# Will this change to a Trainium2 kernel pass its check?

The kernel runs 3 model parts in a row (nemotron, olmoe, olmo) on the 8 cores of one Trainium2 chip. It is written with Tile and Bass and kept as a source tree under src/, which a build step joins into one file. The check builds it, runs it in the instruction-level simulator with the race detector on, and compares the outputs with a reference. The source before the change passes.

## The change

~~~diff
--- a/src/common/norms.py
+++ b/src/common/norms.py
@@ -1,6 +1,8 @@
 from src.common.types import ACT
-def rsqrt(p, out, total, scale, eps):
+def rsqrt(p, out, total, scale, eps, last=None):
     n = out.shape[0]
     p.nc.scalar.activation(out, total, ACT.Ln, scale=scale, bias=p.arena[eps][:n])
-    p.nc.scalar.activation(out, out, ACT.Exp, scale=-0.5)
+    ins = p.nc.scalar.activation(out, out, ACT.Exp, scale=-0.5)
+    if last:
+        last(ins)
 
--- /dev/null
+++ b/src/common/pipeline.py
@@ -0,0 +1,30 @@
+class Engines:
+    def __init__(self, tc):
+        nc = tc.nc
+        self.of = {name: tc.alloc_semaphore("pipe_" + name) for name in ("pe", "dve", "act")}
+        self.queue = {"pe": nc.tensor, "dve": nc.vector, "act": nc.scalar}
+class Pipeline:
+    def __init__(self, p, name):
+        self.tc, self.engines, self.name = p.tc, p.engines, name
+    def __enter__(self):
+        self.done, self.count = {}, dict.fromkeys(self.engines.of, 0)
+        self.guard = self.tc.tile_critical(name=self.name, done=self.done)
+        self.guard.__enter__()
+        return self
+    def __exit__(self, *args):
+        return self.guard.__exit__(*args)
+    def signal(self, engine, ins):
+        ins.then_inc(self.engines.of[engine], 1)
+        self.count[engine] += 1
+        return self.count[engine]
+    def wait(self, engine, on, count):
+        self.engines.queue[engine].wait_ge(self.engines.of[on], count)
+    def uses(self, engine, *tiles, count=None):
+        key = (self.engines.of[engine], count or self.count[engine])
+        self.done.setdefault(key, []).extend(tiles)
+    def chain(self, nc, out, pairs):
+        pairs = list(pairs)
+        for i, (lhsT, rhs) in enumerate(pairs):
+            ins = nc.tensor.matmul(out, lhsT, rhs, start=i == 0, stop=i == len(pairs) - 1)
+        return self.signal("pe", ins)
+
--- a/src/common/program.py
+++ b/src/common/program.py
@@ -10,5 +10,6 @@
     filler: object
     gains: object
     exchange: object
+    engines: object
     cols: object = None
 
--- a/src/olmoe/experts.py
+++ b/src/olmoe/experts.py
@@ -1,36 +1,49 @@
 from src.common import exchange, matmul, norms
+from src.common.pipeline import Pipeline
 from src.common.types import ACT, ALU, F32, P
 from src.olmoe import config as c
-def statistics(p, lane, bank):
-    nc, a, n = p.nc, p.arena, lane.n
-    ps = a.psum(bank, (P, n), F32, "ss2")
-    nc.tensor.matmul(ps[:], a["ones32"][:8, :], a[lane("e_st2all")][:], start=True, stop=True)
-    r = a[lane("e_r2")]
-    norms.rsqrt(p, r[:, 0], ps[:], 1.0 / c.D, c.EPS)
-    nc.vector.tensor_tensor(r[:, 1:], a["e_gateb"][:, :, lane.cols], r[:, 0:1].to_broadcast((P, c.EXPERTS, n)), ALU.mult)
-    a.release(lane("e_st2"), lane("e_st2all"))
-    a.release("e_gateb")
-def up(p, lane, e, banks):
-    nc, a, w = p.nc, p.arena, p.stream
+def up(p, lane, stat_bank, banks):
+    nc, a, w, n = p.nc, p.arena, p.stream, lane.n
+    wide = (P, c.FT, n)
     x = a[lane("e_ugall")][:].rearrange("p r (i t) -> p (r i) t", i=c.TILES)
-    both = []
-    for k, n in enumerate(("gate", "up")):
-        ps = a.psum(banks[k], (P, c.FT, lane.n), F32, n)
-        for f in range(c.FT):
-            matmul.chain(nc, ps[:, f], ((w[f"e_{n}{e}"](j, P * f), x[:, j]) for j in range(c.CH)))
-        both.append(ps)
-    if e == c.EXPERTS - 1:
-        a.release(lane("e_ug"), lane("e_ugall"))
-    return both
-def hidden(p, lane, e, both):
-    nc, a, wide = p.nc, p.arena, (P, c.FT, lane.n)
-    t, r = a[lane(f"e_t{e % 2}")], a[lane("e_r2")]
-    nc.vector.tensor_tensor(t[:, 0], both[0][:], r[:, 0:1].to_broadcast(wide), ALU.mult)
-    nc.scalar.activation(t[:, 0], t[:, 0], ACT.Silu)
-    nc.vector.tensor_tensor(t[:, 1], both[1][:], r[:, 1 + e : 2 + e].to_broadcast(wide), ALU.mult)
-    nc.vector.tensor_tensor(a[lane("e_hid")][:, c.FT * e : c.FT * (e + 1)], t[:, 0], t[:, 1], ALU.mult)
-    if e == c.EXPERTS - 1:
-        a.release(lane("e_t0"), lane("e_t1"), lane("e_r2"))
+    st, r, hid = a[lane("e_st2all")], a[lane("e_r2")], a[lane("e_hid")]
+    temps, gates, ones = [a[lane(f"e_t{k}")] for k in range(2)], a["e_gateb"], a["ones32"]
+    sums = [a.psum(b, wide, F32, "expert") for b in banks]
+    ss = a.psum(stat_bank, (P, n), F32, "ss2")
+    emptied = {}
+    with Pipeline(p, "experts") as s:
+        for e in range(c.EXPERTS):
+            full = []
+            for k, name in enumerate(("gate", "up")):
+                ps, weights = sums[2 * (e % 2) + k], w[f"e_{name}{e}"]
+                if e >= 2:
+                    s.wait("pe", "dve", emptied[e - 2, k])
+                for f in range(c.FT):
+                    count = s.chain(nc, ps[:, f], ((weights(j, P * f), x[:, j]) for j in range(c.CH)))
+                s.uses("pe", *weights.tiles)
+                full.append(count)
+            if e == 0:
+                statistics(p, s, ss, st, r, ones)
+                nc.vector.tensor_tensor(r[:, 1:], gates[:, :, lane.cols], r[:, 0:1].to_broadcast((P, c.EXPERTS, n)), ALU.mult)
+                nc.scalar.preload_act_table(ACT.Silu)
+            t = temps[e % 2]
+            for k in range(2):
+                s.wait("dve", "pe", full[k])
+                scale = r[:, (1 + e) * k : (1 + e) * k + 1].to_broadcast(wide)
+                emptied[e, k] = s.signal("dve", nc.vector.tensor_tensor(t[:, k], sums[2 * (e % 2) + k][:], scale, ALU.mult))
+            s.wait("act", "dve", emptied[e, 0])
+            s.wait("dve", "act", s.signal("act", nc.scalar.activation(t[:, 0], t[:, 0], ACT.Silu)))
+            s.signal("dve", nc.vector.tensor_tensor(hid[:, c.FT * e : c.FT * (e + 1)], t[:, 0], t[:, 1], ALU.mult))
+        s.uses("pe", a[lane("e_ugall")], st, ones)
+        s.uses("act", ss, p.arena[c.EPS])
+        s.uses("dve", hid, r, gates, *sums, *temps)
+    for e in range(c.EXPERTS):
+        w.done(f"e_gate{e}", f"e_up{e}")
+    a.release(lane("e_ug"), lane("e_ugall"), lane("e_t0"), lane("e_t1"), lane("e_r2"), lane("e_st2"), lane("e_st2all"), "e_gateb")
+def statistics(p, s, ss, st, r, ones):
+    nc = p.nc
+    s.wait("act", "pe", s.signal("pe", nc.tensor.matmul(ss[:], ones[:8, :], st[:], start=True, stop=True)))
+    norms.rsqrt(p, r[:, 0], ss[:], 1.0 / c.D, c.EPS, lambda ins: s.wait("dve", "act", s.signal("act", ins)))
 def down(p, lane, banks):
     nc, a, w = p.nc, p.arena, p.stream
     n = 8 * c.TILES // len(banks)
--- a/src/schedule.py
+++ b/src/schedule.py
@@ -4,6 +4,7 @@
 from src.common.exchange import Exchange
 from src.common.filler import Filler
 from src.common.gains import Gains
+from src.common.pipeline import Engines
 from src.common.program import Program
 from src.common.stream import Stream
 from src.common.types import ACT
@@ -79,9 +80,10 @@
     run_all(turn)
     n_prenorm.sums_low(p)
     n_prenorm.normalize_low(p)
+    run_some(multiply, n_prenorm.PER)
     turn = n_prenorm.turn(p, NB, (4, 5, 6))
+    run_all(turn)
     run_all(multiply)
-    run_all(turn)
     n_prenorm.tables(p, 7)
     n_qkv.evacuate(p, NA, qkv_a, 3)
     n_qkv.rotate(p, NA, (3,))
@@ -151,13 +153,7 @@
     p.filler.run(4)
     warm.run(p, 10, 5)
     p.exchange.open("e_recvA", "x2A", "x2B", "o_stall", "o_mixall", "o_yall", "o_recv", "o_ffall")
-    for e in range(4):
-        both = experts.up(p, E, e, ((0, 1), (2, 3))[e % 2])
-        p.stream.done(f"e_gate{e}", f"e_up{e}")
-        if e == 0:
-            experts.statistics(p, E, 4)
-            p.nc.scalar.preload_act_table(ACT.Silu)
-        experts.hidden(p, E, e, both)
+    experts.up(p, E, 4, (0, 1, 2, 3))
     p.nc.scalar.preload_act_table_set(LN_EXP)
     experts.down(p, E, (4, 5, 6, 7))
     p.stream.done(*(f"e_down{e}" for e in range(4)))
@@ -181,7 +177,7 @@
     nc = tc.nc
     gains = Gains(n_config.GAINS + e_config.GAINS + o_config.GAINS)
     arena = Arena(tc, stack, consts.BUFS + gains.plan() + n_plan.BUFS + e_plan.BUFS + o_plan.BUFS)
-    p = Program(tc, nc, ins, outs, arena, Stream(tc, arena), Filler(), gains, Exchange(tc, arena))
+    p = Program(tc, nc, ins, outs, arena, Stream(tc, arena), Filler(), gains, Exchange(tc, arena), Engines(tc))
     pid = nc.gpsimd.partition_id()
     p.cols = lambda n: bass.ds(pid * n, n)
     nc.scalar.preload_act_table_set(LN_EXP)
~~~

## Review

The change puts the experts' gate and up products and their statistics inside one tile_critical section with hand-written semaphore waits, and also reorders run_all calls in src/schedule.py. This read asks what order the phases have in src/schedule.py and what stands around the changed places.

~~~text
$ cat -n src/schedule.py | sed -n '20,99p'
20	from src.olmo import cache
21	from src.olmo import config as o_config
22	from src.olmo import constants
23	from src.olmo import ffn as o_ffn
24	from src.olmo import finish
25	from src.olmo import out_proj as o_out
26	from src.olmo import plan as o_plan
27	from src.olmo import qkv as o_qkv
28	from src.olmoe import attention as e_attention
29	from src.olmoe import config as e_config
30	from src.olmoe.config import ALL_TOKENS as E
31	from src.olmoe import experts
32	from src.olmoe import handover as e_handover
33	from src.olmoe import out_proj as e_out
34	from src.olmoe import plan as e_plan
35	from src.olmoe import prenorm as e_prenorm
36	from src.olmoe import qkv as e_qkv
37	FLOOR = {"nemotron": 60 * 1024, "olmoe": 60 * 1024, "olmo": 32 * 1024}
38	def loads(p):
39	    n_plan.attention_loads(p)
40	    n_plan.ffn_loads(p)
41	    e_plan.attention_loads(p)
42	    for e in range(4):
43	        e_plan.up_loads(p, e)
44	    for e in range(4):
45	        e_plan.down_loads(p, e)
46	    o_plan.turned_keys(p)
47	    for g in range(cache.GROUPS):
48	        o_plan.cache_load(p, "k", g)
49	    o_plan.qkv_loads(p)
50	    for g in range(cache.GROUPS):
51	        o_plan.cache_load(p, "v", g)
52	    o_plan.rest_loads(p)
53	def run_some(units, n):
54	    for _ in range(n):
55	        next(units, None)
56	def run_all(units):
57	    for _ in units:
58	        pass
59	LN_EXP = "natural_log_exp_and_others"
60	def nemotron(p):
61	    n_prenorm.load(p)
62	    p.stream.pump()
63	    p.exchange.open("n_mixallA", "n_mixallB", "n_ugallA", "n_stallA", "n_ugallB", "n_stallB")
64	    consts.build(p.nc, p.arena)
65	    n_prenorm.load_late(p)
66	    p.gains.load(p)
67	    e_prenorm.load(p)
68	    constants.load(p)
69	    warm.run(p, 26, 7)
70	    n_prenorm.normalize_top(p)
71	    n_prenorm.gains(p, 3)
72	    turn = n_prenorm.turn(p, NA, (4, 5, 6))
73	    outs_a, qkv_a = n_qkv.tiles(p, NA, (0, 1))
74	    multiply = n_qkv.multiply(p, NA, outs_a)
75	    run_some(turn, 2)
76	    for _ in range(2):
77	        run_some(multiply, n_prenorm.PER)
78	        run_some(turn, 1)
79	    run_all(turn)
80	    n_prenorm.sums_low(p)
81	    n_prenorm.normalize_low(p)
82	    turn = n_prenorm.turn(p, NB, (4, 5, 6))
83	    run_all(multiply)
84	    run_all(turn)
85	    n_prenorm.tables(p, 7)
86	    n_qkv.evacuate(p, NA, qkv_a, 3)
87	    n_qkv.rotate(p, NA, (3,))
88	    outs_b, qkv_b = n_qkv.tiles(p, NB, (2,))
89	    multiply = n_qkv.multiply(p, NB, outs_b)
90	    run_some(multiply, 12)
91	    n_attention.scores(p, 0, (4,))
92	    n_attention.weights(p, 0)
93	    run_all(multiply)
94	    n_qkv.release(p)
95	    n_attention.mix(p, NA, 0, (5, 6))
96	    n_attention.send(p, NA)
97	    n_qkv.evacuate(p, NB, qkv_b, 3)
98	    n_qkv.rotate(p, NB, (3,))
99	    n_attention.scores(p, 1, (4, 5))
~~~

The change also replaces the expert loop with one call of experts.up. This read asks what precedes and follows that loop in src/schedule.py.

~~~text
$ cat -n src/schedule.py | sed -n '100,179p'
100	    n_prenorm.own_slice(p, (0, 7))
101	    n_attention.weights(p, 1)
102	    warm.run(p, 6, 7)
103	    n_attention.mix(p, NB, 1, (4, 5, 6))
104	    n_attention.send(p, NB)
105	    p.gains.build(p, 7)
106	    n_prenorm.gains_behind(p)
107	    n_out.run(p, NA, (0, 1, 2))
108	    e_prenorm.constants(p, (7, 3))
109	    constants.run(p, 7)
110	    warm.run(p, 6, 7)
111	    n_out.run(p, NB, (4, 5, 6))
112	    p.stream.done("n_wo")
113	    for lane in (NA, NB):
114	        n_handover.unshift(p, lane)
115	    p.exchange.open("n_recvA", "x1A", "n_recvB", "x1B", "e_stallA", "e_mixallA", "e_ugallA", "e_st2allA")
116	    tiles = n_ffn.up_fast(p, NA, (0, 1, 2), 3)
117	    n_ffn.hidden_fast(p, NA, tiles)
118	    up = n_ffn.up_slow(p, NB, (0, 1))
119	    n_ffn.statistics(p, NB, 3)
120	    run_all(up)
121	    n_ffn.release(p, "up")
122	    n_ffn.down_fast(p, NA, (3, 4, 5, 6, 7, 2))
123	    down = n_ffn.down_slow(p, NB, (4, 5))
124	    run_some(down, 4)
125	    n_handover.run(p, NA, 3)
126	    run_all(down)
127	    n_ffn.release(p, "down")
128	    n_ffn.send(p, NB)
129	    warm.run(p, 20, 7)
130	def olmoe(p):
131	    e_prenorm.own_slice(p, E)
132	    e_prenorm.run(p, E)
133	    qk, v = e_qkv.multiply(p, E, (0, 1))
134	    p.stream.done("e_wq", "e_wk", "e_wv")
135	    e_prenorm.statistics(p, E, 2)
136	    e_qkv.send_sums(p, E, qk, 3)
137	    e_qkv.rotate(p, E, v, 4)
138	    n_handover.run(p, NB, 5)
139	    p.filler.add(n_handover.output(p, NA, (6, 7)))
140	    p.filler.run(1)
141	    e_attention.norm(p, E, 2)
142	    e_attention.scores(p, E, (0,))
143	    e_attention.weights(p, E)
144	    p.filler.run(1)
145	    e_attention.mix(p, E, (1, 3))
146	    p.filler.run(2)
147	    p.filler.add(n_handover.output(p, NB, (6, 7)))
148	    warm.run(p, 10, 5)
149	    e_out.run(p, E, (0, 2))
150	    p.stream.done("e_wo")
151	    p.filler.run(4)
152	    warm.run(p, 10, 5)
153	    p.exchange.open("e_recvA", "x2A", "x2B", "o_stall", "o_mixall", "o_yall", "o_recv", "o_ffall")
154	    for e in range(4):
155	        both = experts.up(p, E, e, ((0, 1), (2, 3))[e % 2])
156	        p.stream.done(f"e_gate{e}", f"e_up{e}")
157	        if e == 0:
158	            experts.statistics(p, E, 4)
159	            p.nc.scalar.preload_act_table(ACT.Silu)
160	        experts.hidden(p, E, e, both)
161	    p.nc.scalar.preload_act_table_set(LN_EXP)
162	    experts.down(p, E, (4, 5, 6, 7))
163	    p.stream.done(*(f"e_down{e}" for e in range(4)))
164	def olmo(p):
165	    p.filler.add(cache.turn_keys(p, (0, 1, 2)))
166	    p.filler.run(12)
167	    e_handover.run(p, E, 3)
168	    p.filler.finish()
169	    o_qkv.run(p)
170	    o_attention.scores(p)
171	    o_attention.softmax(p)
172	    o_attention.mix(p)
173	    run_all(e_handover.output(p, (4, 5)))
174	    o_out.run(p)
175	    p.nc.scalar.preload_act_table(ACT.Silu)
176	    o_ffn.up(p)
177	    p.nc.scalar.preload_act_table_set(LN_EXP)
178	    o_ffn.down(p, (6, 7))
179	    finish.run(p, (0, 1))
~~~

The critical section takes a done mapping from semaphore and count to tiles. This search asks where the libraries define tile_critical and its done argument, and where alloc_semaphore is defined.

~~~text
$ grep -rnE 'tile_critical|def alloc_semaphore|done=' lib/concourse
(library or docs, not printed)
~~~

The phases stand in order in src/schedule.py, with the expert loop at lines 154 to 160, and the library search pointed to lib/concourse/tile_rust.pyi line 849 for tile_critical and line 734 for alloc_semaphore. This read asks what the body entry waits for and what done= promises for each tile, semaphore and count.

~~~text
$ cat -n lib/concourse/tile_rust.pyi | sed -n '848,927p'
(library or docs, not printed)
~~~

Those lines showed only the signature of tile_critical; the meaning of done= was not shown. This search asks which pages in docs/ state the entry waits, the exit, the done mapping and same-engine order.

~~~text
$ grep -rnE 'tile_critical|done=|done\b.*critical' docs
(library or docs, not printed)
~~~

The search pointed to docs/trainium-docs/programming-models/02-tile.md lines 118 to 160, on raw bodies without inserted waits, values counted from entry, and lists of whole tiles. This read asks what done= requires: which body accesses need their own waits, which semaphore values cover each tile, and what must be listed.

~~~text
$ cat -n docs/trainium-docs/programming-models/02-tile.md | sed -n '116,166p'
(library or docs, not printed)
~~~

Lines 118 to 164 showed that with done= Tile orders each body instruction behind earlier work on the tensors it uses, and later code that depends on a listed tile behind that tile's value, and that it puts no waits between one body instruction and another. The hazards now are: same-engine reads of fresh writes without a wait; PSUM reuse; listed counts; weight tiles released only after all four experts; longer-lived tiles; the moved turn. This read asks which same-engine and count rules the numbered list gives.

~~~text
$ cat -n docs/trainium-docs/programming-models/02-tile.md | sed -n '166,200p'
(library or docs, not printed)
~~~

The numbered list, item 2, leaves the order of the body's own instructions to waits and drains, but did not say whether one engine's successive instructions need one. In the change, Exp reads what Ln wrote on the scalar queue, and the vector queue reads r and t[:, 1] after its own writes. This search asks what docs/ says about such same-engine dependencies and about the race detector.

~~~text
$ grep -rnE '[Ss]ame[- ]engine|within (one|an|the same) engine|on (the same|one) engine.*(order|race|wait|drain)|race detector|pipelined? .*(write|read).*(engine|drain)|in[- ]order.*(engine|complet)' docs
(library or docs, not printed)
~~~

The search showed that docs/trainium-docs/programming-models/01-bass.md line 203 calls same-engine waits often required, and pointed to docs/trainium-docs/engines/02-vector-engine.md line 325 on reads after writes under the relaxed ordering mode. This read asks whether that mode is always in force, and what the page reports for consecutive vector instructions.

~~~text
$ cat -n docs/trainium-docs/engines/02-vector-engine.md | sed -n '314,358p'
(library or docs, not printed)
~~~

Besides the relaxed mode, the kernel may pick another one, and weights may be freed too late. This search asks where src/ sets an ordering mode, and where Stream in src/common hands out, pumps and ends the weight tiles.

~~~text
$ grep -rnE 'ordering|relaxed|strict|race|TileContext|def (done|pump|tiles|release|psum|__getitem__)|bufs=|\.tiles|class |_ahead|room|self\.free' src
src/nemotron/ffn.py:55:def release_temps(p, lane):
src/nemotron/ffn.py:84:def release(p, what):
src/nemotron/qkv.py:9:def tiles(p, lane, banks):
src/nemotron/qkv.py:36:def release(p):
src/schedule.py:73:    outs_a, qkv_a = n_qkv.tiles(p, NA, (0, 1))
src/schedule.py:88:    outs_b, qkv_b = n_qkv.tiles(p, NB, (2,))
src/common/filler.py:2:class Filler:
src/common/arena.py:5:class Buf:
src/common/arena.py:15:class Bytes:
src/common/arena.py:17:        self.free, self.clock = [(0, size, 0)], 0
src/common/arena.py:20:        for a, b, t in self.free:
src/common/arena.py:39:        self.free = sorted(x for a, b, t in self.free for x in ((a, min(b, a0), t), (max(a, b0), b, t)) if x[0] < x[1])
src/common/arena.py:43:        self.free = sorted([*self.free, (lo, hi, self.clock)])
src/common/arena.py:44:class Arena:
src/common/arena.py:48:        self.pool = stack.enter_context(tc.sbuf_pool(name="arena", bufs=1))
src/common/arena.py:49:        self.banks = stack.enter_context(tc.psum_pool(name="banks", bufs=1))
src/common/arena.py:51:        self.tiles, self.at, self.gone, self.count = {}, {}, set(), 0
src/common/arena.py:52:    def __getitem__(self, name):
src/common/arena.py:53:        if name not in self.tiles:
src/common/arena.py:57:            assert at is not None, f"no room for {name} ({b.nbytes} bytes) below {self.floor}; {self.largest()}"
src/common/arena.py:59:            self.tiles[name] = self.raw(b.shape, b.dtype, at, name)
src/common/arena.py:60:        return self.tiles[name]
src/common/arena.py:63:    def release(self, *names):
src/common/arena.py:65:            del self.tiles[name]
src/common/arena.py:71:    def psum(self, bank, shape, dtype, name="ps"):
src/common/gains.py:3:class Gains:
src/common/stream.py:7:class Weights:
src/common/stream.py:9:        self.name, self.step, self.runs, self.run, self.tiles, self.bytes = name, step, runs, run, [], []
src/common/stream.py:14:        assert i < len(self.tiles), f"chunk {j} of {self.name} is not loaded"
src/common/stream.py:15:        return self.tiles[i][:, j % self.step, d : d + n]
src/common/stream.py:17:class Piece:
src/common/stream.py:21:class Stream:
src/common/stream.py:34:    def pump(self):
src/common/stream.py:42:            w.tiles.append(self.arena.raw(shape, BF16, lo, f"{w.name}_{len(w.tiles)}"))
src/common/stream.py:47:                with self.tc.tile_critical(name="load", done={(sem, 16): [w.tiles[-1]]}):
src/common/stream.py:48:                    self.nc.sync.dma_start(out=w.tiles[-1][:], in_=src).then_inc(sem, 16)
src/common/stream.py:49:    def done(self, *names):
src/common/stream.py:54:    def __getitem__(self, name):
src/common/lanes.py:3:class Lane:
src/common/exchange.py:6:class Exchange:
(44 lines in all)
~~~

The page calls relaxed ordering the default, reports stale reads on trn2 for some pairs of successive instructions of one engine with no semaphore between them (such as a tensor_reduce statistic taken as the next scalar operand), and leaves the semaphore to the author of raw code; the search printed no ordering mode in src/. It placed Weights and Stream in src/common/stream.py. This read asks whether a chunk for experts 2 and 3 can be missing when done comes after all four experts.

~~~text
$ cat -n src/common/stream.py | sed -n '1,70p'
1	from collections import deque
2	from dataclasses import dataclass
3	from src.common.arena import USABLE
4	from src.common.types import BF16, BYTES, P
5	RING = 8
6	PIECE = 2**19
7	class Weights:
8	    def __init__(self, name, step, runs, run):
9	        self.name, self.step, self.runs, self.run, self.tiles, self.bytes = name, step, runs, run, [], []
10	    def __call__(self, j, at, n=P):
11	        r, d = divmod(at, self.run)
12	        assert d + n <= self.run
13	        i = j // self.step * self.runs + r
14	        assert i < len(self.tiles), f"chunk {j} of {self.name} is not loaded"
15	        return self.tiles[i][:, j % self.step, d : d + n]
16	@dataclass
17	class Piece:
18	    weights: Weights
19	    src: object
20	    shape: tuple
21	class Stream:
22	    def __init__(self, tc, arena):
23	        self.tc, self.nc, self.arena = tc, tc.nc, arena
24	        self.waiting, self.live = deque(), {}
25	        self.ring = deque(tc.alloc_semaphore(f"stream{i}") for i in range(RING))
26	    def load(self, name, src, shape, run=None):
27	        run = run or shape[2]
28	        step = shape[1] if src is None else min(shape[1], max(1, PIECE // (run * BYTES[BF16] * P)))
29	        w = self.live[name] = Weights(name, step, shape[2] // run, run)
30	        for a in range(0, shape[1], step):
31	            b = min(a + step, shape[1])
32	            for r in range(0, shape[2], run):
33	                self.waiting.append(Piece(w, None if src is None else src[:, a:b, r : r + run], (P, b - a, run)))
34	    def pump(self):
35	        while self.waiting:
36	            w, shape = self.waiting[0].weights, self.waiting[0].shape
37	            n = shape[1] * shape[2] * BYTES[BF16]
38	            lo = self.arena.bytes.take(n, self.arena.floor, USABLE)
39	            if lo is None:
40	                return
41	            w.bytes.append((lo, lo + n))
42	            w.tiles.append(self.arena.raw(shape, BF16, lo, f"{w.name}_{len(w.tiles)}"))
43	            src = self.waiting.popleft().src
44	            if src is not None:
45	                sem = self.ring[0]
46	                self.ring.rotate(-1)
47	                with self.tc.tile_critical(name="load", done={(sem, 16): [w.tiles[-1]]}):
48	                    self.nc.sync.dma_start(out=w.tiles[-1][:], in_=src).then_inc(sem, 16)
49	    def done(self, *names):
50	        for name in names:
51	            for lo, hi in self.live.pop(name).bytes:
52	                self.arena.bytes.give(lo, hi)
53	        self.pump()
54	    def __getitem__(self, name):
55	        return self.live[name]
~~~

Line 14 of src/common/stream.py asserts that a chunk is loaded; the same-engine dependencies Ln to Exp and r to its reader on the vector queue are open too. This search asks how the simulator's race detector in lib/ treats two accesses of one engine.

~~~text
$ grep -rnE '([Rr]ace.{0,80}([Ss]ame|one|single)[- ](engine|queue))|(([Ss]ame|one|single)[- ](engine|queue).{0,80}[Rr]ace)|same_engine|strict_order|relaxed[ _]order|in_order_engine' lib/concourse
(library or docs, not printed)
~~~

The last search pointed to lib/concourse/sdma_sim.py line 166 alone, about transfers, so the detector's rule for one engine was not shown; likewise src/common/stream.py showed that a missing chunk depends on free bytes, which stays open. The question for the check is whether the unguarded Ln to Exp and vector dependencies are reported.

## Verdict

1. The change moves the four up and gate experts and the statistics into one tile_critical body with done=. Before, Tile put waits on the data dependencies of ACT and DVE, within one engine too; 02-tile.md line 118 says that it adds none between the instructions of a body.
2. Cross-engine order holds in the diff: PE waits for emptied[e - 2, k] before it reuses sums, DVE waits for full[k], ACT waits for emptied[e, 0], and DVE waits for Silu. The counts of signal rise by 1 per increment, and done= counts from entry. No cycle shows.
3. Same-engine order is lost. In norms.rsqrt, Exp reads out just after Ln wrote it on the scalar queue, and only Exp signals. On DVE, r[:, 1:] is written without a signal and read as scale for k=1. t[:, 1] is read by the product for hid, while Silu waited only for emptied[e, 0].
4. 02-vector-engine.md line 325 reports stale reads for some same-engine pairs without a semaphore, though not for Ln and Exp, and leaves the semaphore to the author of raw code. This weighs most: likely an unordered write and read pair is reported first at Ln and Exp.
5. Open: w.done now follows all experts, so the assert at stream.py line 14 could fire if the arena has no free bytes for a chunk; it was not computed. Placement of tiles released later, the body of the moved n_prenorm.turn, and the detector's own rule for one engine were not read either.

Forecast: data race.

## The check

~~~text
tile_stack_nemotron_olmoe_olmo.py: 43 modules, 1634 lines
E   concourse.bass_interp.WorkerRaceCondition: Worker process crashed during simulation: 1 (exit code 1), 2 (exit code 1), 3 (exit code 1), 4 (exit code 1), 5 (exit code 1), 6 (exit code 1), 7 (exit code 1), 8 (exit code 1)
E   Worker 1 raised bass_rust.RaceCondition: Single-core race (core 0)
E   READ(e_r2A_2899) without proper synchronization with prior op WRITE(e_r2A_2899) which is Activation instruction #117, but this READ is only synchronized with Activation instructions through #115.
E   Prior Instruction I-3040 : ACT Activation wait:S[pipe_pe]>=9 out=[dt.float32@e_r2A_2899_set:[[640, 128], [1, 128]]] in=[dt.float32@ss2_93_2907_set:[[128, 128], [1, 128]], dt.float32@eps5_447_set:[[1, 128], [1, 1]], 0.00048828125, 0] func=ActivationFunctionType.Ln  layer=timed_kernel
E   Current Instruction I-3041 : ACT Activation out=[dt.float32@e_r2A_2899_set:[[640, 128], [1, 128]]] in=[dt.float32@e_r2A_2899_set:[[640, 128], [1, 128]], 0, -0.5, 0] func=ActivationFunctionType.Exp  update:S[pipe_act]++1 layer=timed_kernel
E   Prior WRITE AP: PhysicalAccessPattern(ap=[[640, 128], [1, 128]], offset=0, dtype=dt.float32, dynamic_ap_info=None, memref='e_r2A_2899', memsetref='e_r2A_2899_set', shape_register=None, bass_ap=None)
E   Current READ AP: PhysicalAccessPattern(ap=[[640, 128], [1, 128]], offset=0, dtype=dt.float32, dynamic_ap_info=None, memref='e_r2A_2899', memsetref='e_r2A_2899_set', shape_register=None, bass_ap=None)
E   Shadow view of prior WRITE:1119
E   Shadow view of current READ:1119
E   Prior Instruction Traceback:
E     File "test_sim_stack_nemotron_olmoe_olmo.py", line 1161, in test_tile_stack_nemotron_olmoe_olmo
E       _rtest()
E     File "test_sim_stack_nemotron_olmoe_olmo.py", line 867, in test_tile_stack_nemotron_olmoe_olmo
E       _ret = tile_stack_nemotron_olmoe_olmo_kernel(tc, ins, outs)
E     File "src/main.py:10, in tile_stack_nemotron_olmoe_olmo_kernel
E       schedule__run(tc, stack, ins, outs)
E     File "src/schedule.py:188, in schedule__run
E       layer(p)
E     File "src/schedule.py:156, in schedule__olmoe
E       olmoe_experts__up(p, olmoe_config__ALL_TOKENS, 4, (0, 1, 2, 3))
E     File "src/olmoe/experts.py:26, in olmoe_experts__up
E       olmoe_experts__statistics(p, s, ss, st, r, ones)
E     File "src/olmoe/experts.py:46, in olmoe_experts__statistics
E       common_norms__rsqrt(p, r[:, 0], ss[:], 1.0 / olmoe_config__D, olmoe_config__EPS, lambda ins: s.wait("dve", "act", s.signal("act", ins)))
E     File "src/common/norms.py:4, in common_norms__rsqrt
E       p.nc.scalar.activation(out, total, common_types__ACT.Ln, scale=scale, bias=p.arena[eps][:n])
E   Current Instruction Traceback:
E     File "test_sim_stack_nemotron_olmoe_olmo.py", line 1161, in test_tile_stack_nemotron_olmoe_olmo
E       _rtest()
E     File "test_sim_stack_nemotron_olmoe_olmo.py", line 867, in test_tile_stack_nemotron_olmoe_olmo
E       _ret = tile_stack_nemotron_olmoe_olmo_kernel(tc, ins, outs)
E     File "src/main.py:10, in tile_stack_nemotron_olmoe_olmo_kernel
E       schedule__run(tc, stack, ins, outs)
E     File "src/schedule.py:188, in schedule__run
E       layer(p)
E     File "src/schedule.py:156, in schedule__olmoe
E       olmoe_experts__up(p, olmoe_config__ALL_TOKENS, 4, (0, 1, 2, 3))
E     File "src/olmoe/experts.py:26, in olmoe_experts__up
E       olmoe_experts__statistics(p, s, ss, st, r, ones)
E     File "src/olmoe/experts.py:46, in olmoe_experts__statistics
...
E     File "src/common/norms.py:5, in common_norms__rsqrt
E       ins = p.nc.scalar.activation(out, out, common_types__ACT.Exp, scale=-0.5)
E   caused by RuntimeError: in instruction I-3041: OpDebugInfo(OpDebugInfoData { op_name: None, tensorizer_id: None, filename: Some("tile_stack_nemotron_olmoe_olmo.py"), lineno: Some(547), bass_funcname: Some("common_norms__rsqrt"), kernel_name: Some("test_tile_stack_nemotron_olmoe_olmo:timed_kernel"), 
E   (The other workers' errors are in this exception's `raised`, and on stderr.)
1 failed
~~~

## Finding the cause

The message names Exp in src/common/norms.py line 5 reading e_r2A without synchronization with the write by Ln of line 4, so this same-engine read lacks a wait; the vector reads of r and t[:, 1] lack one too. Two waits may then stand ahead of one instruction. This search asks how wait_ge is defined in lib/concourse/bass.py.

~~~text
$ grep -rnE 'def wait_ge|one wait|single wait|more than one wait|pending_wait|multiple waits' lib/concourse/bass.py
(nothing)
~~~

The callers of rsqrt matter as well, since its signature would gain an argument. This search asks which lines of src/ call rsqrt and use signal or wait of the Pipeline.

~~~text
$ grep -rnE 'rsqrt\(|s\.wait|s\.signal|wait_ge|Pipeline\(' src
src/nemotron/ffn.py:14:    norms.rsqrt(p, m[:, 1], m[:, 2], 1.0, c.EPS)
src/nemotron/prenorm.py:36:    norms.rsqrt(p, stat[:, 61:62], stat[:, 61:62], 1.0, c.EPS)
src/nemotron/prenorm.py:44:    norms.rsqrt(p, stat[:, 61:62], stat[:, 2:3], 1.0 / c.D, c.EPS)
src/common/pipeline.py:21:        self.engines.queue[engine].wait_ge(self.engines.of[on], count)
src/common/norms.py:2:def rsqrt(p, out, total, scale, eps, last=None):
src/olmoe/experts.py:14:    with Pipeline(p, "experts") as s:
src/olmoe/experts.py:20:                    s.wait("pe", "dve", emptied[e - 2, k])
src/olmoe/experts.py:31:                s.wait("dve", "pe", full[k])
src/olmoe/experts.py:33:                emptied[e, k] = s.signal("dve", nc.vector.tensor_tensor(t[:, k], sums[2 * (e % 2) + k][:], scale, ALU.mult))
src/olmoe/experts.py:34:            s.wait("act", "dve", emptied[e, 0])
src/olmoe/experts.py:35:            s.wait("dve", "act", s.signal("act", nc.scalar.activation(t[:, 0], t[:, 0], ACT.Silu)))
src/olmoe/experts.py:36:            s.signal("dve", nc.vector.tensor_tensor(hid[:, c.FT * e : c.FT * (e + 1)], t[:, 0], t[:, 1], ALU.mult))
src/olmoe/experts.py:45:    s.wait("act", "pe", s.signal("pe", nc.tensor.matmul(ss[:], ones[:8, :], st[:], start=True, stop=True)))
src/olmoe/experts.py:46:    norms.rsqrt(p, r[:, 0], ss[:], 1.0 / c.D, c.EPS, lambda ins: s.wait("dve", "act", s.signal("act", ins)))
src/olmoe/attention.py:8:    norms.rsqrt(p, a[lane("e_rqk")][:], ps[:], 1.0 / c.D, c.EPS)
src/olmoe/prenorm.py:34:    norms.rsqrt(p, a[lane("e_rstdb")][:], ps[:, :n], 1.0 / c.D, c.EPS)
src/olmoe/prenorm.py:35:    norms.rsqrt(p, a[lane("e_rstdt")][:], ps[:n, n:], 1.0 / c.D, c.EPS)
src/olmo/attention.py:28:    norms.rsqrt(p, small[:, 0:2], r[:, 0:2], 1.0 / c.D, c.EPS)
src/olmo/out_proj.py:25:    norms.rsqrt(p, a[r][:], ss[:], 1.0 / c.D, c.EPS)
~~~

The first search found no definition of wait_ge in lib/concourse/bass.py, so its form was not shown; the second listed one caller of rsqrt with a callback, src/olmoe/experts.py line 46. The question for this run is whether signalled waits on the engine's own writes, at Ln, at r and at t[:, 1], order every read inside the section.

The race detector names instruction I-3041, the Exp of src/common/norms.py line 5, which reads e_r2A on ACT while the Ln of line 4, also on ACT, writes it without a semaphore increment, and no wait stands between the two; the Exp is synchronized only through Activation instruction 115 and the Ln is 117. The change calls rsqrt from statistics (src/olmoe/experts.py line 46) inside the Pipeline's tile_critical body, where Tile adds no waits between the instructions, those of one engine included. Two more reads on DVE have the same fault: scale reads r[:, 1:] that DVE wrote without a signal in the e == 0 branch, and the product into hid (line 36) reads t[:, 1], although Silu waited only for emptied[e, 0] and DVE does not wait for emptied[e, 1] ahead of that product.

~~~diff
--- a/src/common/norms.py
+++ b/src/common/norms.py
@@ -1,7 +1,9 @@
 from src.common.types import ACT
-def rsqrt(p, out, total, scale, eps, last=None):
+def rsqrt(p, out, total, scale, eps, first=None, last=None):
     n = out.shape[0]
-    p.nc.scalar.activation(out, total, ACT.Ln, scale=scale, bias=p.arena[eps][:n])
+    ins = p.nc.scalar.activation(out, total, ACT.Ln, scale=scale, bias=p.arena[eps][:n])
+    if first:
+        first(ins)
     ins = p.nc.scalar.activation(out, out, ACT.Exp, scale=-0.5)
     if last:
         last(ins)
--- a/src/olmoe/experts.py
+++ b/src/olmoe/experts.py
@@ -24,7 +24,7 @@
                 full.append(count)
             if e == 0:
                 statistics(p, s, ss, st, r, ones)
-                nc.vector.tensor_tensor(r[:, 1:], gates[:, :, lane.cols], r[:, 0:1].to_broadcast((P, c.EXPERTS, n)), ALU.mult)
+                s.wait("dve", "dve", s.signal("dve", nc.vector.tensor_tensor(r[:, 1:], gates[:, :, lane.cols], r[:, 0:1].to_broadcast((P, c.EXPERTS, n)), ALU.mult)))
                 nc.scalar.preload_act_table(ACT.Silu)
             t = temps[e % 2]
             for k in range(2):
@@ -33,6 +33,7 @@
                 emptied[e, k] = s.signal("dve", nc.vector.tensor_tensor(t[:, k], sums[2 * (e % 2) + k][:], scale, ALU.mult))
             s.wait("act", "dve", emptied[e, 0])
             s.wait("dve", "act", s.signal("act", nc.scalar.activation(t[:, 0], t[:, 0], ACT.Silu)))
+            s.wait("dve", "dve", emptied[e, 1])
             s.signal("dve", nc.vector.tensor_tensor(hid[:, c.FT * e : c.FT * (e + 1)], t[:, 0], t[:, 1], ALU.mult))
         s.uses("pe", a[lane("e_ugall")], st, ones)
         s.uses("act", ss, p.arena[c.EPS])
@@ -43,7 +44,8 @@
 def statistics(p, s, ss, st, r, ones):
     nc = p.nc
     s.wait("act", "pe", s.signal("pe", nc.tensor.matmul(ss[:], ones[:8, :], st[:], start=True, stop=True)))
-    norms.rsqrt(p, r[:, 0], ss[:], 1.0 / c.D, c.EPS, lambda ins: s.wait("dve", "act", s.signal("act", ins)))
+    first, last = (lambda ins, to=to: s.wait(to, "act", s.signal("act", ins)) for to in ("act", "dve"))
+    norms.rsqrt(p, r[:, 0], ss[:], 1.0 / c.D, c.EPS, first, last)
 def down(p, lane, banks):
     nc, a, w = p.nc, p.arena, p.stream
     n = 8 * c.TILES // len(banks)
~~~

The race at Exp should disappear, and neither DVE read inside the section should raise one, since each own-engine read now waits for a signalled write. The counts in done= come from Pipeline.count and rise with the added signals. The check likely passes; the moved turn in src/schedule.py was not read and is the remaining risk.

~~~text
tile_stack_nemotron_olmoe_olmo.py: 43 modules, 1638 lines
Relative error of output 0 in the simulator: 5.199e-03
Relative error of output 1 in the simulator: 5.935e-03
Relative error of output 2 in the simulator: 7.795e-03
1 passed
~~~

The fix was run again with one part left out at a time (lines of the changed kernel):
- src/common/norms.py:2: needed; without it: E   NameError: name 'first' is not defined
- src/common/norms.py:4: needed; without it: E   concourse.bass_interp.WorkerRaceCondition: Worker process crashed during simulation: 1 (exit code 1), 2 (exit code 1), 3 (exit code 1), 4 (exit code 1), 5 (exit code 1), 6 (exit code 1), 7 (exit c
- src/olmoe/experts.py:27: needed; without it: E   concourse.bass_interp.WorkerRaceCondition: Worker process crashed during simulation: 1 (exit code 1), 2 (exit code 1), 3 (exit code 1), 4 (exit code 1), 5 (exit code 1), 6 (exit code 1), 7 (exit c
- src/olmoe/experts.py:36: needed; without it: E   concourse.bass_interp.WorkerRaceCondition: Worker process crashed during simulation: 1 (exit code 1), 2 (exit code 1), 3 (exit code 1), 4 (exit code 1), 5 (exit code 1), 6 (exit code 1), 7 (exit c
- src/olmoe/experts.py:46: needed; without it: E   concourse.bass_interp.WorkerRaceCondition: Worker process crashed during simulation: 1 (exit code 1), 2 (exit code 1), 3 (exit code 1), 4 (exit code 1), 5 (exit code 1), 6 (exit code 1), 7 (exit c

## Why

The change calls norms.rsqrt inside the tile_critical body "experts"; as 02-tile.md states, Tile adds no waits between the instructions of such a body, not even within one engine. The Exp in src/common/norms.py read e_r2A, written by the Ln before it on ACT, with no wait between them, and the check raised RaceCondition for this pair. Two DVE reads in src/olmoe/experts.py had the same gap: r[:, 1:] as scale, and t[:, 1] in the product for hid. With signalled waits at all three places the check passed; leaving out any one gave a WorkerRaceCondition, whose named pair the shortened output does not show. In these runs, the Ln and Exp pair held as ordinary Tile code and in the section with a signalled wait, and failed there without one.

Read before the verdict: src/schedule.py:20-99, src/schedule.py:100-179, lib/concourse/tile_rust.pyi:848-927, docs/trainium-docs/programming-models/02-tile.md:116-166, docs/trainium-docs/programming-models/02-tile.md:166-200, docs/trainium-docs/engines/02-vector-engine.md:314-358, src/common/stream.py:1-70.
